# Will this change to a Trainium2 kernel pass its check?

The kernel runs 3 model parts in a row (sdxl, openelm, qwen317) on the 8 cores of one Trainium2 chip. It is written with Tile and Bass and kept as a source tree under src/, which a build step joins into one file. The check builds it, runs it in the instruction-level simulator with the race detector on, and compares the outputs with a reference. The source before the change passes.

## The change

~~~diff
--- a/src/common/exchange.py
+++ b/src/common/exchange.py
@@ -43,13 +43,23 @@
         self._broadcast(name, src, dst, critical, repeat=pattern)
     def scatter(self, name, src, pattern, dst=None, critical=True):
         self._broadcast(name, src, dst, critical, rearrange=pattern)
-    def swap(self, name, src):
+    def swap(self, name, src, critical=True):
         dst, sem, local = self.k.tile(name)[:], self.sems[name], self.local.pop()
         for arm in self.k.tc.SwitchCoreId([mybir.EngineType.Pool], n=128):
             peer = get_cc_xor_peer_info(arm.logical, 1)
             engines = bin(peer.peer_dma_mask).count("1")
             self.cc.remote_dma(dst, src, remote_sem=sem, local_sem=local, pid=peer.peer_pid, routing_id=peer.peer_routing_id, dma_engine_mask=peer.peer_dma_mask)
-        self._announce(name, engines, local, engines, src, dst)
+        self._announce(name, engines, local, engines, src, dst, critical)
+    def to_same_parity(self, name, src):
+        dst, sem, local, total = self.k.tile(name), self.sems[name], self.local.pop(), 0
+        for arm in self.k.tc.SwitchCoreId([mybir.EngineType.Pool], n=128):
+            slot, total = dst[:, arm.logical % CORES // 2], 0
+            for x in (2, 4, 6):
+                peer = get_cc_xor_peer_info(arm.logical, x)
+                self.cc.remote_dma(slot, src, remote_sem=sem, local_sem=local, pid=peer.peer_pid, routing_id=peer.peer_routing_id, dma_engine_mask=peer.peer_dma_mask)
+                total += bin(peer.peer_dma_mask).count("1")
+            self.k.nc.gpsimd.tensor_copy(slot, src)
+        self._announce(name, total, local, total, src, dst[:], critical=False)
     def to_first(self, name, src):
         dst, sem = self.k.tile(name)[0 : src.shape[0]], self.sems[name]
         for arm in self.k.tc.SwitchCoreId([mybir.EngineType.Pool], n=128):
--- a/src/common/rows.py
+++ b/src/common/rows.py
@@ -16,6 +16,13 @@
             for j in range(2):
                 rhs = right[j][:, c * half : (c + 1) * half]
                 k.nc.tensor.matmul(ps[64 * j : 64 * j + 64, :], left, rhs, start=i == 0 and more != "rest", stop=i == len(steps) - 1 and more != "first")
+def both(k, outs, steps, lhs, w):
+    for c, ps in enumerate(outs):
+        n_cols = ps.shape[-1]
+        for i, n in enumerate(steps):
+            for who in range(2):
+                rhs = w(n)[:, c * n_cols : (c + 1) * n_cols]
+                k.nc.tensor.matmul(ps[64 * who : 64 * who + 64, :], lhs(n, who), rhs, start=i == 0, stop=i == len(steps) - 1)
 def turned(k, columns):
     rows = columns[0].shape[0]
     ps = k.bank("tr", [P, len(columns), rows], BF16)
--- a/src/common/stream.py
+++ b/src/common/stream.py
@@ -4,8 +4,8 @@
         return [(out, src)]
     return [(out[:, m], src[:, m]) for m in range(src.shape[1])]
 SHORT = {
-    "s_wcq01", "s_wup0", "s_wup1", "s_wdown0", "o_wo0", "o_wo1", "o_wo2", "o_wgate0", "o_wgate1", "o_wup1", "o_wdown0",
-    "q_wgate1", "q_wgate2", "q_wgate3", "q_wgate4",
+    "s_wcq1", "s_wco1", "s_wgate0", "s_wup1", "s_wdown0", "s_wdown1", "o_wq0", "o_wo1", "o_wo2", "o_wgate1", "o_wup0",
+    "o_wup1", "o_wdown0", "o_wdown1", "q_wgate1", "q_wgate2", "q_wgate3", "q_wgate4",
 }
 class Stream:
     def __init__(self, k, loads, depth=12):
--- a/src/openelm/plan.py
+++ b/src/openelm/plan.py
@@ -13,12 +13,12 @@
     region("o_pick", [2, 64], F32, "start", "q_ffn"),
 ]
 WEIGHTS = [
-    *[region(f"o_wq{n}", [2, 3, 768], BF16, "s_ln3", "o_qkv", "s_ffn1") for n in range(2)],
+    *[region(f"o_wq{n}", [2, 3, 768], BF16, ("s_cq", "s_ln3")[n], "o_qkv", ("s_cq", "s_ffn1")[n]) for n in range(2)],
     region("o_wkv", [2, 4, 3, 192], BF16, "s_ln3", "o_qkv", "s_ffn1"),
-    *[region(f"o_wo{n}", [2, 1536], BF16, ("s_ln3", "s_red1")[n // 2], "o_wo", ("s_ffn1", "s_red1")[n // 2]) for n in range(3)],
+    *[region(f"o_wo{n}", [2, 1536], BF16, "s_ln3", "o_wo", "s_ffn1") for n in range(3)],
     *[region(f"o_wgate{c}", [2, 3, 448], BF16, "s_red1", "q_ffn") for c in range(2)],
     *[region(f"o_wup{c}", [2, 3, 448], BF16, "o_kv", "q_ffn", "o_attn") for c in range(2)],
-    *[region(f"o_wdown{n}", [2, 1536], BF16, "o_in", "q_ffn", ("o_attn", "o_ffn0")[n]) for n in range(2)],
+    *[region(f"o_wdown{n}", [2, 1536], BF16, ("o_kv", "o_in")[n], "q_ffn", ("o_attn", "o_ffn0")[n]) for n in range(2)],
 ]
 WORK = [
     *[region(f"o_rms{n}_small", [8], F32, s, s) for n, s in ((1, "o_in"), (2, "o_wo"))],
--- a/src/schedule.py
+++ b/src/schedule.py
@@ -21,8 +21,7 @@
 from src.sdxl.plan import REGIONS, USES
 LOADS = [
     "s_wk", "s_wv", "s_mem", "s_wq", "s_wo", "s_wckv",
-    *[f"s_w{n}{j}{part}" for n in ("cq", "co") for part in range(2) for j in range(2)],
-    *[f"s_w{n}{j}" for n in ("gate", "up", "down") for j in range(2)],
+    *[f"s_w{n}{j}" for n in ("cq", "co", "gate", "up", "down") for j in range(2)],
     "o_wq0", "o_wq1", "o_wkv", "o_wo0", "o_wo1", "o_wo2", *[f"o_w{n}{c}" for n in ("gate", "up", "down") for c in range(2)],
     *[f"q_wgate{j}" for j in range(6)], *[f"q_wup{j}" for j in range(6)], *[f"q_wdown{n}{m}" for n in range(2) for m in range(6)],
 ]
@@ -39,7 +38,7 @@
     consts.early(k, cfg.EPS)
     qkv.prepare(k)
     load.pad(k)
-    k.exchange.open(sends=19)
+    k.exchange.open(sends=21)
     consts.moves(k)
     consts.sums(k)
     small = vectors.load(k) + load.own_rows(k)
@@ -66,7 +65,7 @@
     resume(k, "s_oproj", behind=issued)
     oproj.self_out(k, x1)
     k.exchange.settle()
-    at(k, "s_cq")
+    resume(k, "s_cq", early=True)
     crossattn.queries(k)
     at(k, "s_cattn")
     crossattn.attend(k)
--- a/src/sdxl/ckv.py
+++ b/src/sdxl/ckv.py
@@ -15,18 +15,18 @@
     chain(nc, ps[:], ((memT[:, kt, :], w[:, :, kt, :]) for kt in range(cfg.SRC_KT)))
     own = k.tile("s_ckv")
     nc.vector.tensor_copy(own[:], ps[:])
-    k.exchange.gather("s_ckv_all", own[:].rearrange("p t c -> p (t c)"), "R p c -> S p R c", dst=k.tile("s_ckv_all")[:].rearrange("p r t c -> p r (t c)"), critical=False)
+    k.exchange.to_same_parity("s_ckv_all", own[:])
 def values(k):
     nc, V, flat = k.nc, k.tile("s_Vc"), k.tile("s_cv")
-    nc.vector.tensor_copy(flat[:].rearrange("p (r c) -> p r c", r=8), k.tile("s_ckv_all")[:, :, 1, :])
+    nc.vector.tensor_copy(flat[:].rearrange("p (r c) -> p r c", r=4), k.tile("s_ckv_all")[:, :, 1, :])
     nc.vector.tensor_copy(V[:, :, 0:64], flat[:].rearrange("p (h e) -> p h e", e=64))
 def flatten(k):
     k.nc.gpsimd.memset(k.tile("s_Vc")[:, :, 64:65], 1.0)
-    k.nc.scalar.copy(k.tile("s_ck")[:].rearrange("p (r c) -> p r c", r=8), k.tile("s_ckv_all")[:, :, 0, :])
+    k.nc.scalar.copy(k.tile("s_ck")[:].rearrange("p (r c) -> p r c", r=4), k.tile("s_ckv_all")[:, :, 0, :])
     values(k)
-def turn(k, half):
-    ps, lo = k.bank("tr", [P, 5, P], BF16), 5 * half
+def turn(k):
+    ps = k.bank("tr", [P, 5, P], BF16)
     for t in range(5):
-        k.nc.tensor.transpose(ps[:, t, :], k.tile("s_ck")[:, (lo + t) * P : (lo + t + 1) * P], k.ident[:])
-    k.nc.scalar.copy(k.tile("s_kcT")[:, lo : lo + 5, :], ps[:])
+        k.nc.tensor.transpose(ps[:, t, :], k.tile("s_ck")[:, t * P : (t + 1) * P], k.ident[:])
+    k.nc.scalar.copy(k.tile("s_kcT")[:], ps[:])
 
--- a/src/sdxl/config.py
+++ b/src/sdxl/config.py
@@ -15,9 +15,11 @@
 SCALE = 0.125
 ALL = ("core_a", "core_b", "hbm")
 GROUP = ("core_a", "core_b")
+BY_PARITY = ("hbm", "core_a", "core_b")
 SPEC = {
     "sdxl_w_q": (None, GROUP), "sdxl_w_k": (None, GROUP), "sdxl_w_v": (None, GROUP),
-    "sdxl_w_o": (GROUP, None), "sdxl_w_ck": (None, ALL), "sdxl_w_cv": (None, ALL),
+    "sdxl_w_o": (GROUP, None), "sdxl_w_ck": (None, BY_PARITY), "sdxl_w_cv": (None, BY_PARITY),
+    "sdxl_w_cq": (None, "hbm"), "sdxl_w_co": ("hbm", None),
     "sdxl_w_gate": (None, ALL), "sdxl_b_gate": (ALL,), "sdxl_w_up": (None, ALL), "sdxl_b_up": (ALL,),
     "sdxl_w_down": (ALL, None),
 }
--- a/src/sdxl/crossattn.py
+++ b/src/sdxl/crossattn.py
@@ -1,25 +1,25 @@
 from src.common.core import ACT, ALU, BF16, P, X
 from src.common.order import warm
-from src.common.rows import project, strides, tiles, transposed
+from src.common.rows import both, strides, tiles, transposed
 from src.sdxl import ckv
 from src.sdxl import config as cfg
-from src.sdxl.oproj import ORDER, row_banks, square
+from src.sdxl.oproj import ORDER, row_banks
 def queries(k):
-    nc, h2T, qc, outs = k.nc, k.tile("s_h2T"), k.tile("s_qc"), row_banks(k)
+    nc, qc, outs = k.nc, k.tile("s_qc"), row_banks(k)
     ckv.flatten(k)
-    weight = lambda n, j: square(k, "cq", *n)[:, j * cfg.SPLIT : (j + 1) * cfg.SPLIT]
-    project(k, outs, ORDER, lambda n: h2T[:, n[1], 64 * n[0] : 64 * n[0] + 64], weight, cfg.SPLIT, between=lambda: ckv.turn(k, 0))
+    ckv.turn(k)
+    warm(k, 4)
+    hT = [k.tile("s_h2T"), k.tile("s_h2T_peer")]
+    both(k, outs, ORDER, lambda n, who: hT[who][:, n[1], 64 * n[0] : 64 * n[0] + 64], lambda n: k.tile(f"s_wcq{n[0]}")[:, n[1], :])
     nc.vector.tensor_scalar_mul(qc[:, 0:320], outs[0], cfg.SCALE)
     nc.vector.tensor_scalar_mul(qc[:, 320:640], outs[1], cfg.SCALE)
-    ckv.turn(k, 1)
     transposed(k, k.tile("s_qcT"), tiles(qc, 5))
 def scores(k, s):
     nc, qcT, kcT, pc, cmax = k.nc, k.tile("s_qcT"), k.tile("s_kcT"), k.tile("s_Pc"), k.tile("s_cmax")
     view = k.bank("wide_row", [P, 2, 512])[:].rearrange("p a (m q) -> p (a m) q", q=P)
+    rows = slice(64 * s, 64 * s + 64)
     for m in range(5):
-        for j in range(2):
-            rows, cols = slice(64 * s, 64 * s + 64), slice(64 * j, 64 * j + 64)
-            nc.tensor.matmul(view[cols, m, :], qcT[rows, m, cols], kcT[rows, 5 * j + m, :], start=True, stop=True)
+        nc.tensor.matmul(view[:, m, :], qcT[rows, m, :], kcT[rows, m, :], start=True, stop=True)
     nc.vector.tensor_reduce(out=cmax[:, 5 * s : 5 * s + 5], in_=view[:, 0:5, :], axis=X, op=ALU.max, negate=True)
     for m in range(5):
         n = 5 * s + m
@@ -32,9 +32,7 @@
 def mix(k, s):
     nc, pcT, V, ps = k.nc, k.tile("s_PcT"), k.tile("s_Vc"), k.bank("acc", [P, 5, 65])
     for m in range(5):
-        for j in range(2):
-            cols = slice(64 * j, 64 * j + 64)
-            nc.tensor.matmul(ps[cols, m, :], pcT[:, 5 * s + m, cols], V[:, 10 * j + 2 * m + s, :], start=True, stop=True)
+        nc.tensor.matmul(ps[:, m, :], pcT[:, 5 * s + m, :], V[:, 2 * m + s, :], start=True, stop=True)
     r = k.tile("s_crec")[:, 5 * s : 5 * s + 5]
     nc.vector.reciprocal(r, ps[:, :, 64])
     out = k.tile("s_mixc")[:].rearrange("p (m s e) -> p s m e", m=5, s=2)[:, s, :, :]
--- a/src/sdxl/load.py
+++ b/src/sdxl/load.py
@@ -27,11 +27,9 @@
     out["s_wo"] = [(lambda t: t[:, 0:2, :], tiled(w("o")[0:256, :])), (lambda t: t[64:128, 2, :], w("o")[256:320, :])]
     for j in range(2):
         rows = slice(j * cfg.SPLIT, (j + 1) * cfg.SPLIT)
-        for name in ("gate", "up"):
+        for name in ("cq", "gate", "up"):
             out[f"s_w{name}{j}"] = [(whole, blocked(w(name)[rows, :], 5))]
-        for name in ("cq", "co"):
-            for part, ms in enumerate((slice(0, 2), slice(2, 5))):
-                out[f"s_w{name}{j}{part}"] = [(whole, blocked(w(name)[rows, :], 5)[:, ms, :])]
+        out[f"s_wco{j}"] = [(whole, blocked(w("co"), 5)[:, (slice(0, 2), slice(2, 5))[j], :])]
     for n, rows in enumerate((slice(0, 384), slice(384, 640))):
         out[f"s_wdown{n}"] = [(whole, tiled(w("down")[rows, :]))]
     return out
--- a/src/sdxl/oproj.py
+++ b/src/sdxl/oproj.py
@@ -26,14 +26,22 @@
     for lo, hi in ((0, 2), (2, 5)):
         ps, part = turned(k, strides(h2, 5)[lo:hi]), slice(lo, hi)
         affine(k, view(h2T)[:, part], view(ps), gain[:, part], bias[:, part], view(tmp)[:, part])
-def square(k, name, j, m):
-    part = int(m > 1)
-    return k.tile(f"s_w{name}{j}{part}")[:, m - 2 * part, :]
+    k.exchange.swap("s_h2T_peer", h2T[:])
+def cross_products(k, outs, who, **kw):
+    mT = k.tile("s_mixcT")
+    weight = lambda m, j: k.tile(f"s_wco{int(m > 1)}")[:, m if m < 2 else m - 2, j * cfg.SPLIT : (j + 1) * cfg.SPLIT]
+    project(k, outs, range(5), lambda m: mT[:, m, 64 * who : 64 * who + 64], weight, cfg.SPLIT, **kw)
 def cross_out(k):
-    mT, outs = k.tile("s_mixcT"), row_banks(k)
-    weight = lambda n, j: square(k, "co", *n)[:, j * cfg.SPLIT : (j + 1) * cfg.SPLIT]
-    project(k, outs, ORDER, lambda n: mT[:, n[1], 64 * n[0] : 64 * n[0] + 64], weight, cfg.SPLIT, bias="sdxl_b_co")
-    for out, ps, x in zip(halves(k.tile("s_x2")), outs, halves(k.tile("s_x1"))):
-        k.nc.vector.tensor_add(out, ps, x)
+    nc, xp, theirs = k.nc, k.tile("s_xp"), row_banks(k)
+    cross_products(k, theirs, 1)
+    for engine, out, ps in zip("va", halves(xp), theirs):
+        k.copy(engine, out, ps)
+    k.exchange.swap("s_xp_peer", xp[:], critical=False)
+    outs = row_banks(k)
+    cross_products(k, outs, 0, bias="sdxl_b_co", more="first")
+    warm(k, 4)
+    for out, ps, got, x in zip(halves(k.tile("s_x2")), outs, halves(k.tile("s_xp_peer")), halves(k.tile("s_x1"))):
+        nc.tensor.matmul(ps, k.ident[:], got, start=False, stop=True)
+        nc.vector.tensor_add(out, ps, x)
 ORDER = [(j, m) for m in range(5) for j in range(2)]
 
--- a/src/sdxl/plan.py
+++ b/src/sdxl/plan.py
@@ -36,10 +36,10 @@
     region("s_mem", [2048], BF16, "start", "s_ckv"),
     region("s_wckv", [2, 16, 160], BF16, "start", "s_ckv"),
     region("s_wo", [3, 1280], BF16, "start", "s_attn"),
-    *[region(f"s_wcq{j}{part}", [2 + part, 1280], BF16, "start", "s_cq", ("s_attn", "s_oproj")[j * part]) for j in range(2) for part in range(2)],
-    *[region(f"s_wco{j}{part}", [2 + part, 1280], BF16, "s_attn", "s_co", "s_oproj") for j in range(2) for part in range(2)],
-    *[region(f"s_w{n}{j}", [5, 640], BF16, "s_oproj", "o_wo") for n in ("gate", "up") for j in range(2)],
-    *[region(f"s_wdown{n}", [3 - n, 1280], BF16, "s_cq", "o_ffn0", ("s_cq", "s_ffn1")[n]) for n in range(2)],
+    *[region(f"s_wcq{j}", [5, 640], BF16, "start", "s_cq", "s_attn") for j in range(2)],
+    *[region(f"s_wco{n}", [2 + n, 1280], BF16, "s_attn", "s_co", "s_oproj") for n in range(2)],
+    *[region(f"s_w{n}{j}", [5, 640], BF16, "s_oproj", "o_wo", None if (n, j) == ("gate", 0) else "s_cq") for n in ("gate", "up") for j in range(2)],
+    *[region(f"s_wdown{n}", [3 - n, 1280], BF16, "s_cq", "o_ffn0") for n in range(2)],
 ]
 WORK = [
     *[region(f"s_xt{t}", [1280], BF16, "start", "s_ln1") for t in range(2)],
@@ -57,14 +57,15 @@
     *[region(f"s_op{par}", [4, 320], BF16, "s_attn", "s_oproj") for par in range(2)],
     region("s_own_rows", [2, 2, 128], BF16, "start", "s_oproj"),
     region("s_memT", [16, 128], BF16, "s_qkv", "s_ckv"),
-    region("s_ckv", [2, 160], BF16, "s_ckv", "s_cq"),
-    *[region(f"s_c{n}", [1280], BF16, "s_cq", "s_cq") for n in "kv"],
-    region("s_kcT", [10, 128], BF16, "s_cq", "s_cattn"),
-    region("s_Vc", [20, 65], BF16, "s_cq", "s_cattn"),
+    region("s_ckv", [2, 160], BF16, "s_ckv", "s_ln3"),
+    *[region(f"s_c{n}", [640], BF16, "s_cq", "s_cq") for n in "kv"],
+    region("s_kcT", [5, 128], BF16, "s_cq", "s_cattn"),
+    region("s_Vc", [10, 65], BF16, "s_cq", "s_cattn"),
     *[region(f"s_x{n}", [640], F32, a, b) for n, a, b in ((1, "s_oproj", "s_co"), (2, "s_co", "q_in"))],
     region("s_ln2_small", [32], F32, "s_oproj", "s_oproj"),
     region("s_h2", [640], BF16, "s_oproj", "s_oproj"),
-    region("s_h2T", [5, 128], BF16, "s_oproj", "s_cq"),
+    region("s_h2T", [5, 128], BF16, "s_oproj", "s_ln3"),
+    region("s_xp", [640], BF16, "s_co", "s_ln3"),
     region("s_qc", [640], BF16, "s_cq", "s_cq"),
     region("s_qcT", [5, 128], BF16, "s_cq", "s_cattn"),
     region("s_cmax", [10], F32, "s_cattn", "s_cattn"),
@@ -87,12 +88,14 @@
     region("s_begun0", [320], F32, "s_ln3", "q_in"),
     region("s_y0", [320], BF16, "o_ffn0", "q_ffn"),
 ]
-BUFFERS = [region(name, [n], BF16, "start", "end") for name, n in (("x_a", 3072), ("x_b", 3072), ("x_c", 2560), ("x_d", 3072), ("x_e", 3072), ("x_f", 2560), ("x_g", 3072))]
+BUFFERS = [region(name, [n], BF16, "start", "end") for name, n in (("x_a", 3072), ("x_b", 3072), ("x_c", 2560), ("x_d", 3072), ("x_e", 3072), ("x_f", 2560), ("x_g", 3072), ("x_h", 1280))]
 REGIONS = CONSTANTS + SMALL + WEIGHTS + WORK + BUFFERS
 USES = [
     use("s_kv_peer", "x_f", [1418], "start", "s_attn"),
     use("s_op_all", "x_a", [8, 320], "start", "s_oproj"),
-    use("s_ckv_all", "x_b", [8, 2, 160], "start", "s_cattn"),
+    use("s_ckv_all", "x_b", [4, 2, 160], "start", "s_cattn"),
+    use("s_h2T_peer", "x_h", [5, 128], "start", "s_cq"),
+    use("s_xp_peer", "x_h", [640], "start", "s_co", 640),
     *[use(f"s_h3T_all1{half}", "x_d", [8, 160], "s_oproj", "s_ffn1", 1280 * half) for half in range(2)],
     use("s_h3T_all0", "x_c", [8, 320], "s_oproj", "o_wo"),
     use("s_part_all1", "x_a", [8, 320], "s_cq", "s_red1"),
~~~

## Review

The diff adds to_same_parity and gives swap a critical argument in src/common/exchange.py, and raises open(sends=19) to 21 in src/schedule.py. This read asks how that file hands out the local semaphores popped by sends, what _announce does with critical=False, and which wait a reader of a received tile such as s_ckv_all or s_h2T_peer gets.

~~~text
$ cat -n src/common/exchange.py | sed -n '1,75p'
1	from concourse import mybir
2	from concourse.replica_groups import get_cc_xor_peer_info
3	from src.common.core import CORES
4	GROUPS = [list(range(CORES))]
5	PIECES = {"s_op_all": 2, "s_part_all1": 2, "s_part_all0": 2, "q_part_all": 2}
6	class Exchange:
7	    def __init__(self, k):
8	        self.k, self.block, self.cc, self.sems, self.flying, self.sent, self.arrivals = k, None, None, {}, [], {}, []
9	        self.waits = []
10	    def open(self, sends):
11	        uses = self.k.arena.uses.values()
12	        names = [f"{u.name}:{n}" if n else u.name for u in uses for n in range(PIECES.get(u.name, 1))]
13	        tiles = [self.k.tile(n) for n in dict.fromkeys(u.buffer for u in uses)]
14	        self.block = self.k.tc.collective(replica_groups=GROUPS, shared_outs=[t[:] for t in tiles], sems=len(names) + sends)
15	        self.cc = self.block.__enter__()
16	        self.sems, self.local = dict(zip(names, self.cc.sems)), list(self.cc.sems[len(names) :])
17	    def settle(self, count=None):
18	        now, self.flying = (self.flying, []) if count is None else (self.flying[:count], self.flying[count:])
19	        for name, local, inc, src in now:
20	            assert self.k.arena.regions[name].last >= self.k.arena.now, f"{name} is gone, its packets may not be"
21	            self.sent[local] = self.cc.wait_inc(local, inc, acquire_for_writing=[src], block_collective=True)
22	            self.waits.append(self.sent[local].ins)
23	    def gates(self, early=False):
24	        waits, self.arrivals = self.arrivals, []
25	        sent = [self.sent.get(local, arrival) for local, arrival in waits]
26	        return sent, sent if early else [arrival for _, arrival in waits]
27	    def close(self):
28	        self.settle()
29	        assert not self.local, f"{len(self.local)} sends less than planned"
30	        self.block.__exit__(None, None, None)
31	    def _broadcast(self, name, src, dst, critical, **form):
32	        dst, local = self.k.tile(name)[:] if dst is None else dst, self.local.pop()
33	        inc = self.cc.remote_dma_broadcast_einops(dst, src, remote_sem=self.sems[name], local_sem=local, **form)
34	        self._announce(name, inc, local, self.k.nc.gpsimd.remote_dma_broadcast_local_sem_inc, src, dst, critical)
35	    def _announce(self, name, inc, local, local_inc, src, dst, critical=True):
36	        source = next(n for n, t in self.k.tiles.items() if t.tensor.name == src.tensor.name)
37	        self.flying.append((source, local, local_inc, src))
38	        arrival = self.cc.wait_inc(self.sems[name], inc, acquire=[dst])
39	        self.waits.append(arrival.ins)
40	        if critical:
41	            self.arrivals.append((local, arrival))
42	    def gather(self, name, src, pattern, dst=None, critical=True):
43	        self._broadcast(name, src, dst, critical, repeat=pattern)
44	    def scatter(self, name, src, pattern, dst=None, critical=True):
45	        self._broadcast(name, src, dst, critical, rearrange=pattern)
46	    def swap(self, name, src):
47	        dst, sem, local = self.k.tile(name)[:], self.sems[name], self.local.pop()
48	        for arm in self.k.tc.SwitchCoreId([mybir.EngineType.Pool], n=128):
49	            peer = get_cc_xor_peer_info(arm.logical, 1)
50	            engines = bin(peer.peer_dma_mask).count("1")
51	            self.cc.remote_dma(dst, src, remote_sem=sem, local_sem=local, pid=peer.peer_pid, routing_id=peer.peer_routing_id, dma_engine_mask=peer.peer_dma_mask)
52	        self._announce(name, engines, local, engines, src, dst)
53	    def to_first(self, name, src):
54	        dst, sem = self.k.tile(name)[0 : src.shape[0]], self.sems[name]
55	        for arm in self.k.tc.SwitchCoreId([mybir.EngineType.Pool], n=128):
56	            rank = arm.logical % CORES
57	            if rank:
58	                peer = get_cc_xor_peer_info(arm.logical, rank)
59	                self.cc.remote_dma(dst[:, rank, :], src, remote_sem=sem, pid=peer.peer_pid, routing_id=peer.peer_routing_id, dma_engine_mask=peer.peer_dma_mask)
60	            else:
61	                peers = [get_cc_xor_peer_info(arm.logical + r, r) for r in range(1, CORES)]
62	                self.k.nc.gpsimd.tensor_copy(dst[:, 0, :], src)
63	                self.cc.wait_inc(sem, sum(bin(p.peer_dma_mask).count("1") for p in peers), acquire=[dst])
~~~

Exchange pops one local semaphore per swap, gather or scatter (to_first pops none), settle() waits on it and asserts that the source region still lives, and gates() holds arrivals with critical=True alone. New uses of s_h2T_peer and s_xp_peer go through it. This read follows at(k, "s_cq") turned into resume(k, "s_cq", early=True) in src/schedule.py: where do the sends, settle() calls and resume steps lie around s_oproj to o_in?

~~~text
$ cat -n src/schedule.py | sed -n '22,101p'
22	LOADS = [
23	    "s_wk", "s_wv", "s_mem", "s_wq", "s_wo", "s_wckv",
24	    *[f"s_w{n}{j}{part}" for n in ("cq", "co") for part in range(2) for j in range(2)],
25	    *[f"s_w{n}{j}" for n in ("gate", "up", "down") for j in range(2)],
26	    "o_wq0", "o_wq1", "o_wkv", "o_wo0", "o_wo1", "o_wo2", *[f"o_w{n}{c}" for n in ("gate", "up", "down") for c in range(2)],
27	    *[f"q_wgate{j}" for j in range(6)], *[f"q_wup{j}" for j in range(6)], *[f"q_wdown{n}{m}" for n in range(2) for m in range(6)],
28	]
29	def at(k, stage):
30	    k.arena.now = AT[stage]
31	    k.stream.pump()
32	def resume(k, stage, early=False, behind=None):
33	    k.stream.gate([[*gate, *filter(None, [behind])] for gate in k.exchange.gates(early)])
34	    at(k, stage)
35	def sdxl(k):
36	    load.columns(k)
37	    k.find_index()
38	    load.x_tiles(k)
39	    consts.early(k, cfg.EPS)
40	    qkv.prepare(k)
41	    load.pad(k)
42	    k.exchange.open(sends=19)
43	    consts.moves(k)
44	    consts.sums(k)
45	    small = vectors.load(k) + load.own_rows(k)
46	    k.later = o_load.rope_inputs(k) + o_load.mask_inputs(k) + o_load.gains(k)
47	    k.nc.gpsimd.tensor_copy(k.tile("s_cols32")[:], k.tile("s_cols")[:])
48	    k.stream.pump(until="s_wq")
49	    k.stream.small = small
50	    k.arena.set_banks(tr=(0, 1, 6, 7), warm=(5,))
51	    at(k, "s_ln1")
52	    k.stream.flush()
53	    warm(k, 20)
54	    ln1.run(k)
55	    at(k, "s_qkv")
56	    k.arena.set_banks(tr=(0, 1), mm=(2, 3, 4, 5), acc=(6, 7), stat=(7,), row=(2, 3, 4, 5), wide_row=(2, 4), warm=(6,))
57	    qkv.run(k)
58	    at(k, "s_attn")
59	    selfattn.attend(k)
60	    k.arena.now = AT["s_ckv"]
61	    ckv.project(k)
62	    issued = k.nc.gpsimd.memset(k.tile("mark")[:], 0.0)
63	    k.exchange.settle(2)
64	    x1 = oproj.begin(k)
65	    warm(k, 2)
66	    resume(k, "s_oproj", behind=issued)
67	    oproj.self_out(k, x1)
68	    k.exchange.settle()
69	    at(k, "s_cq")
70	    crossattn.queries(k)
71	    at(k, "s_cattn")
72	    crossattn.attend(k)
73	    at(k, "s_co")
74	    oproj.cross_out(k)
75	    at(k, "s_ln3")
76	    ffn.norm_and_gather(k)
77	    resume(k, "s_ffn1")
78	    k.arena.set_banks(tr=(0, 1), mm=(4, 5, 2, 3), wide=(6,), stat=(7,), warm=(7,))
79	    o_load.rope(k)
80	    o_load.mask(k)
81	    q_inputs.place(k)
82	    ffn.keep(k, 0, ffn.begin(k, 0, "mm", more=False))
83	    y1 = ffn.begin(k, 1, "wide")
84	    warm(k, 7)
85	    ffn.critical(k, "mm")
86	    resume(k, "s_red1")
87	    k.arena.set_banks(tr=(0, 1), mm=(2, 3, 6), bg=(4, 5), wide=(6, 3), acc=(7,), stat=(7,), warm=(7,))
88	    k.filler.add(ffn.background(k, 0, "bg"))
89	    k.filler.take(4)
90	    warm(k, 1)
91	    ffn.reduce(k, 1, y1)
92	    ffn.send_out(k, 1)
93	def openelm(k):
94	    k.arena.now = AT["o_in"]
95	    o_load.pad(k)
96	    k.stream.pump()
97	    ffn.store(k, 1)
98	    k.nc.gpsimd.memset(k.tile("o_V")[:, :, :, 64:65], 1.0)
99	    o_inputs.run(k)
100	    at(k, "o_qkv")
101	    o_qkv.run(k)
~~~

The schedule calls oproj.self_out, to which the diff adds the swap of s_h2T, at line 67, settle() at 68, then stage s_cq; cross_out sits at 74 and resume("s_ffn1") at 77. The diff also edits SHORT and the sixth region field, so this read asks how src/common/stream.py orders loads, what SHORT, depth and gate() mean, and whether gated loads could queue ahead of waits that they need.

~~~text
$ cat -n src/common/stream.py | sed -n '1,70p'
1	from src.common.order import after
2	def by_block(out, src):
3	    if len(src.shape) < 3 or src.ap[1][0] == src.shape[-1]:
4	        return [(out, src)]
5	    return [(out[:, m], src[:, m]) for m in range(src.shape[1])]
6	SHORT = {
7	    "s_wcq01", "s_wup0", "s_wup1", "s_wdown0", "o_wo0", "o_wo1", "o_wo2", "o_wgate0", "o_wgate1", "o_wup1", "o_wdown0",
8	    "q_wgate1", "q_wgate2", "q_wgate3", "q_wgate4",
9	}
10	class Stream:
11	    def __init__(self, k, loads, depth=12):
12	        self.k, self.todo, self.count, self.gates, self.small = k, list(loads), 0, [], []
13	        self.sections = []
14	        self.sems = [k.tc.alloc_semaphore(f"stream{n}") for n in range(depth)]
15	    def gate(self, gates):
16	        self.gates = gates
17	    def start(self, small=3):
18	        k, (name, parts) = self.k, self.todo.pop(0)
19	        tile, sem = k.tile(name), self.sems[self.count % len(self.sems)]
20	        self.count += 1
21	        pieces = [piece for part, src in parts for piece in by_block(part(tile), src)]
22	        with k.tc.tile_critical(name=f"load_{name}", done={(sem, 16 * len(pieces)): [tile]}) as section:
23	            for part, src in pieces:
24	                kw = {"max_dma_last_dim": 1600} if name in SHORT else {}
25	                k.nc.sync.dma_start(out=part, in_=src, **kw).then_inc(sem, 16)
26	        self.sections = [*self.sections[1 - len(self.sems) :], section]
27	        for inst in self.gates[0] if self.gates else ():
28	            after(k.tc, section, inst.ins, "the stream pauses for an exchange")
29	        self.gates = self.gates[-1:]
30	        for _ in range(min(small, len(self.small))):
31	            self.small.pop(0)()
32	    def flush(self):
33	        while self.small:
34	            self.small.pop(0)()
35	    def pump(self, until=None):
36	        k = self.k
37	        while self.todo and k.arena.regions[self.todo[0][0]].load <= k.arena.now:
38	            name = self.todo[0][0]
39	            self.start()
40	            if name == until:
41	                break
~~~

Stream.pump loads in LOADS order once the region's load stage has come, and once gate() has been called, the next section is put after the first list of gates and later ones after the last; sems are reused after 12 loads. The diff adds buffer x_h, shrinks s_ckv_all in x_b and moves the ends of s_ckv and s_h2T and adds s_xp. This read of src/sdxl/plan.py asks which later uses share x_a to x_h, and at what stages.

~~~text
$ cat -n src/sdxl/plan.py | sed -n '28,107p'
28	]
29	SMALL = [
30	    region("s_cols", [2, 10], BF16, "start", "s_qkv"),
31	    region("s_cols32", [2, 10], F32, "start", "s_qkv"),
32	    region("s_xown", [1280], BF16, "start", "s_oproj"),
33	]
34	WEIGHTS = [
35	    *[region(f"s_w{n}", [10, 320], BF16, "start", "s_qkv") for n in "qkv"],
36	    region("s_mem", [2048], BF16, "start", "s_ckv"),
37	    region("s_wckv", [2, 16, 160], BF16, "start", "s_ckv"),
38	    region("s_wo", [3, 1280], BF16, "start", "s_attn"),
39	    *[region(f"s_wcq{j}{part}", [2 + part, 1280], BF16, "start", "s_cq", ("s_attn", "s_oproj")[j * part]) for j in range(2) for part in range(2)],
40	    *[region(f"s_wco{j}{part}", [2 + part, 1280], BF16, "s_attn", "s_co", "s_oproj") for j in range(2) for part in range(2)],
41	    *[region(f"s_w{n}{j}", [5, 640], BF16, "s_oproj", "o_wo") for n in ("gate", "up") for j in range(2)],
42	    *[region(f"s_wdown{n}", [3 - n, 1280], BF16, "s_cq", "o_ffn0", ("s_cq", "s_ffn1")[n]) for n in range(2)],
43	]
44	WORK = [
45	    *[region(f"s_xt{t}", [1280], BF16, "start", "s_ln1") for t in range(2)],
46	    *[region(f"s_xn{t}", [1280], BF16, "s_ln1", "s_ln1") for t in range(2)],
47	    *[region(f"s_ln1_small{t}", [32], F32, "s_ln1", "s_ln1") for t in range(2)],
48	    region("s_hT", [10, 256], BF16, "s_ln1", "s_qkv"),
49	    region("s_QT", [3, 256], BF16, "s_qkv", "s_attn"),
50	    region("s_kv", [1418], BF16, "start", "s_attn"),
51	    *[region(f"s_P{n}", [512], BF16, "s_attn", "s_attn") for n in range(4)],
52	    *[region(f"s_PT{n}", [4, 128], BF16, "s_attn", "s_attn") for n in range(4)],
53	    region("s_nmax", [10], F32, "s_attn", "s_attn"),
54	    region("s_rec", [10], F32, "s_attn", "s_attn"),
55	    region("s_mix", [2, 320], BF16, "s_attn", "s_attn"),
56	    *[region(f"s_mixT{par}", [3, 128], BF16, "s_attn", "s_attn") for par in range(2)],
57	    *[region(f"s_op{par}", [4, 320], BF16, "s_attn", "s_oproj") for par in range(2)],
58	    region("s_own_rows", [2, 2, 128], BF16, "start", "s_oproj"),
59	    region("s_memT", [16, 128], BF16, "s_qkv", "s_ckv"),
60	    region("s_ckv", [2, 160], BF16, "s_ckv", "s_cq"),
61	    *[region(f"s_c{n}", [1280], BF16, "s_cq", "s_cq") for n in "kv"],
62	    region("s_kcT", [10, 128], BF16, "s_cq", "s_cattn"),
63	    region("s_Vc", [20, 65], BF16, "s_cq", "s_cattn"),
64	    *[region(f"s_x{n}", [640], F32, a, b) for n, a, b in ((1, "s_oproj", "s_co"), (2, "s_co", "q_in"))],
65	    region("s_ln2_small", [32], F32, "s_oproj", "s_oproj"),
66	    region("s_h2", [640], BF16, "s_oproj", "s_oproj"),
67	    region("s_h2T", [5, 128], BF16, "s_oproj", "s_cq"),
68	    region("s_qc", [640], BF16, "s_cq", "s_cq"),
69	    region("s_qcT", [5, 128], BF16, "s_cq", "s_cattn"),
70	    region("s_cmax", [10], F32, "s_cattn", "s_cattn"),
71	    region("s_crec", [10], F32, "s_cattn", "s_cattn"),
72	    region("s_Pc", [10, 128], BF16, "s_cattn", "s_cattn"),
73	    region("s_PcT", [10, 128], BF16, "s_cattn", "s_cattn"),
74	    region("s_mixc", [640], BF16, "s_cattn", "s_cattn"),
75	    region("s_mixcT", [5, 128], BF16, "s_cattn", "s_co"),
76	    region("s_ln2_t", [5, 128], F32, "s_oproj", "s_oproj"),
77	    region("s_ln3_t", [10, 32], F32, "s_ln3", "s_ln3"),
78	    region("s_ln3_small", [32], F32, "s_ln3", "s_ln3"),
79	    region("s_h3", [640], BF16, "s_ln3", "s_ln3"),
80	    *[region(f"s_h3T{n}", [10, 32 if n == "0" else 16], BF16, "s_ln3", "s_red1") for n in ("10", "11", "0")],
81	    *[region(f"s_act{n}", [256], BF16, "s_ffn1", "o_wo") for n in range(5)],
82	    region("s_hid1", [5, 256], BF16, "s_ffn1", "s_ffn1"),
83	    region("s_hid0", [5, 256], BF16, "s_red1", "o_ffn0"),
84	    *[region(f"s_part1{half}", [4, 320], BF16, "s_ffn1", "o_qkv") for half in range(2)],
85	    *[region(f"s_part0{half}", [4, 320], BF16, "s_red1", "q_in") for half in range(2)],
86	    region("s_y1", [320], BF16, "s_red1", "o_red0"),
87	    region("s_begun0", [320], F32, "s_ln3", "q_in"),
88	    region("s_y0", [320], BF16, "o_ffn0", "q_ffn"),
89	]
90	BUFFERS = [region(name, [n], BF16, "start", "end") for name, n in (("x_a", 3072), ("x_b", 3072), ("x_c", 2560), ("x_d", 3072), ("x_e", 3072), ("x_f", 2560), ("x_g", 3072))]
91	REGIONS = CONSTANTS + SMALL + WEIGHTS + WORK + BUFFERS
92	USES = [
93	    use("s_kv_peer", "x_f", [1418], "start", "s_attn"),
94	    use("s_op_all", "x_a", [8, 320], "start", "s_oproj"),
95	    use("s_ckv_all", "x_b", [8, 2, 160], "start", "s_cattn"),
96	    *[use(f"s_h3T_all1{half}", "x_d", [8, 160], "s_oproj", "s_ffn1", 1280 * half) for half in range(2)],
97	    use("s_h3T_all0", "x_c", [8, 320], "s_oproj", "o_wo"),
98	    use("s_part_all1", "x_a", [8, 320], "s_cq", "s_red1"),
99	    use("s_part_all0", "x_b", [8, 320], "s_co", "q_in"),
100	    use("s_y_all1", "x_f", [8, 320], "s_oproj", "o_attn"),
101	    use("s_y_all0", "x_f", [8, 320], "o_wo", "end"),
102	]
~~~

The lines showed that s_part_all0 takes x_b from s_co while s_ckv_all holds it to s_cattn; in the diff s_ckv, s_h2T and s_xp end at s_ln3. cross_out leaves the s_xp send in flying before line 76 calls ffn.norm_and_gather. This read of src/sdxl/ffn.py asks where flying sends are settled in and after that stage, and which gates they give.

~~~text
$ cat -n src/sdxl/ffn.py | sed -n '1,70p'
1	from src.common import mlp, pipeline
2	from src.common.core import ACT, P
3	from src.common.linear import chain
4	from src.common.norms import layer_norm_pair
5	from src.common.order import warm
6	from src.common.rows import halves, strides, turned
7	from src.common.vectors import bias_row, column
8	from src.sdxl import config as cfg
9	def norm_and_gather(k):
10	    x2, h3 = k.tile("s_x2"), k.tile("s_h3")
11	    layer_norm_pair(k, halves(h3), halves(x2), cfg.EPS, "s_ln3", lambda: warm(k, 3), lambda: warm(k, 6))
12	    turn = turned(k, strides(h3, 5))[:].rearrange("p m (j h r q) -> p (m j) h r q", j=2, h=2, r=2)
13	    tmp = k.tile("s_ln3_t")
14	    view = lambda ap: ap.rearrange("p k (h q) -> p k h q", q=16)
15	    for name, halves_of in (("10", slice(0, 1)), ("11", slice(1, 2)), ("0", slice(0, 2))):
16	        own, par, n = k.tile(f"s_h3T{name}"), int(name[0]), 16 * (halves_of.stop - halves_of.start)
17	        gain, bias = (column(k, f"sdxl_{v}_m", "vectors5").unsqueeze(2).to_broadcast([P, 10, n]) for v in "gb")
18	        k.nc.vector.tensor_mul(view(tmp[:, :, 0:n]), turn[:, :, halves_of, par, :], view(gain))
19	        k.nc.vector.tensor_add(own[:], tmp[:, :, 0:n], bias)
20	        k.exchange.gather(f"s_h3T_all{name}", own[:].rearrange("p k n -> p (k n)"), "R p c -> S p R c", critical=par == 1)
21	    k.exchange.settle()
22	def hidden(k, par, half=None):
23	    hT = k.tile("s_h3T_all0" if half is None else f"s_h3T_all1{half}")
24	    lo, tokens = (0, 256) if half is None else (128 * half, 128)
25	    own = lambda t: t[..., lo : lo + tokens]
26	    rhs = lambda n: hT[:, :, 16 * n : 16 * n + 16] if half is not None else hT[:, :, n * 32 : (n + 1) * 32].rearrange("p r (h q) -> p h r q", h=2)
27	    weight = lambda i, n, cols: k.tile(f"s_w{('gate', 'up')[i]}{n % 2}")[:, n // 2, cols]
28	    acts, bias = [own(k.tile(f"s_act{n}")) for n in range(5)], tuple(column(k, f"sdxl_b_{n}") for n in ("gate", "up"))
29	    return k.tile(f"s_hid{par}")[:, :, lo : lo + tokens], tokens, cfg.KT, rhs, weight, range(0, cfg.HID, P), ACT.Gelu_apprx_tanh, acts, bias
30	def down(k, par, half):
31	    hid, part = k.tile(f"s_hid{par}"), k.tile(f"s_part{par}{half}")
32	    lhs = lambda mt: hid[:, mt, half * P : (half + 1) * P]
33	    rhs = lambda c, mt: k.tile(f"s_wdown{mt // 3}")[:, mt % 3, c * 320 : (c + 1) * 320]
34	    return [part[:, j, :] for j in range(4)], lhs, rhs, cfg.HT, cfg.QUARTER
35	def critical(k, banks):
36	    names = ["s_h3T_all10", "s_hid1", *(f"s_w{n}{j}" for n in ("gate", "up", "down") for j in range(2))]
37	    firsts = [hidden(k, 1, half) for half in range(2)]
38	    parts = [(k.tile(f"s_part1{half}"), half, down(k, 1, half)) for half in range(2)]
39	    pipeline.mlp(k, banks, [k.whole(n) for n in dict.fromkeys(names)], k.tile("s_hid1"), [k.tile(f"s_act{n}") for n in range(5)], firsts, parts)
40	    for half in range(2):
41	        send_part(k, 1, half)
42	    k.exchange.settle()
43	def send_part(k, par, half):
44	    name = (f"s_part_all{par}", f"s_part_all{par}:1")[half]
45	    dst = k.tile(f"s_part_all{par}")[64 * half : 64 * half + 64, :, :]
46	    k.exchange.scatter(name, k.tile(f"s_part{par}{half}")[:], "R (S q) j c -> S (j q) R c", dst=dst, critical=par == 1)
47	def begin(k, par, group, more=True):
48	    ps, x2, row = k.bank(group, [P, cfg.QUARTER]), k.tile("s_x2"), bias_row(k, "sdxl_b_down")
49	    for jj in range(2):
50	        k.nc.tensor.matmul(ps[:], k.spread[:, 2 * par + jj, :], x2[:, jj * 320 : (jj + 1) * 320], start=jj == 0, stop=False)
51	    for j4 in range(4):
52	        k.nc.tensor.matmul(ps[32 * j4 : 32 * j4 + 32, :], k.ones[0:1, 0:32], row[:, j4 * 320 : (j4 + 1) * 320], start=False, stop=not more)
53	    return ps
54	def keep(k, par, ps):
55	    k.nc.scalar.copy(k.tile(f"s_begun{par}")[:], ps[:])
56	def reduce(k, par, ps=None):
57	    got, y, begun = k.tile(f"s_part_all{par}"), k.tile(f"s_y{par}"), ps is not None
58	    ps = ps if begun else k.bank("wide", [P, cfg.QUARTER])
59	    chain(k.nc, ps[:], ((k.by_piece[:], got[:, r, :]) for r in range(8)), first=not begun)
60	    if begun:
61	        k.nc.vector.tensor_copy(y[:], ps[:])
62	    else:
63	        k.nc.vector.tensor_add(y[:], ps[:], k.tile(f"s_begun{par}")[:])
64	def send_out(k, par):
65	    k.exchange.to_first(f"s_y_all{par}", k.tile(f"s_y{par}")[:])
66	def store(k, par, engines="s"):
67	    every = k.tile(f"s_y_all{par}")
68	    rows = k.outs[0].rearrange("(h s q r) n -> r h q s n", h=2, s=8, r=2)
69	    for j4 in range(4):
70	        for half in range(2):
~~~

Line 21 of ffn.py settles all flying sends in s_ln3, so s_xp with last stage s_ln3 meets the assert at exchange.py line 20; gates then hold arrivals of s_h3T_all10 and 11. Hunks in oproj.py split cross_out over two row_banks calls. This read asks what row_banks, self_out and ORDER do.

~~~text
$ cat -n src/sdxl/oproj.py | sed -n '1,42p'
1	from src.common.core import P
2	from src.common.linear import chain
3	from src.common.norms import layer_norm_pair
4	from src.common.order import warm
5	from src.common.rows import affine, halves, project, strides, turned
6	from src.common.vectors import column
7	from src.sdxl import config as cfg
8	def row_banks(k):
9	    return [k.bank("row", [P, 320])[:] for _ in range(2)]
10	def begin(k):
11	    outs, x = row_banks(k), k.tile("s_xown")
12	    own = lambda n, j: x[0:64, j * cfg.SPLIT : (j + 1) * cfg.SPLIT]
13	    project(k, outs, [0], lambda n: k.tile("regroup")[0:64, :], own, cfg.SPLIT, bias="sdxl_b_o", more="first")
14	    return outs
15	def self_out(k, outs):
16	    nc, got, place, x1 = k.nc, k.tile("s_op_all"), k.tile("s_own_rows"), k.tile("s_x1")
17	    for c, out in enumerate(outs):
18	        chain(nc, out, ((place[:, r % 2, c, :], got[:, r, :]) for r in range(8)), first=False)
19	    h2, h2T = k.tile("s_h2"), k.tile("s_h2T")
20	    layer_norm_pair(k, halves(h2), outs, cfg.EPS, "s_ln2", lambda: warm(k, 3), lambda: warm(k, 6), True)
21	    for out, ps in zip(halves(x1), outs):
22	        nc.scalar.copy(out, ps)
23	    view, tmp = (lambda t: t[:].rearrange("p m (j i) -> p m j i", j=2)), k.tile("s_ln2_t")
24	    wide = lambda column: column.rearrange("p (m j) -> p m j", j=2).unsqueeze(3).to_broadcast([P, 5, 2, 64])
25	    gain, bias = (wide(column(k, f"sdxl_{n}_c", "vectors5")) for n in "gb")
26	    for lo, hi in ((0, 2), (2, 5)):
27	        ps, part = turned(k, strides(h2, 5)[lo:hi]), slice(lo, hi)
28	        affine(k, view(h2T)[:, part], view(ps), gain[:, part], bias[:, part], view(tmp)[:, part])
29	def square(k, name, j, m):
30	    part = int(m > 1)
31	    return k.tile(f"s_w{name}{j}{part}")[:, m - 2 * part, :]
32	def cross_out(k):
33	    mT, outs = k.tile("s_mixcT"), row_banks(k)
34	    weight = lambda n, j: square(k, "co", *n)[:, j * cfg.SPLIT : (j + 1) * cfg.SPLIT]
35	    project(k, outs, ORDER, lambda n: mT[:, n[1], 64 * n[0] : 64 * n[0] + 64], weight, cfg.SPLIT, bias="sdxl_b_co")
36	    for out, ps, x in zip(halves(k.tile("s_x2")), outs, halves(k.tile("s_x1"))):
37	        k.nc.vector.tensor_add(out, ps, x)
38	ORDER = [(j, m) for m in range(5) for j in range(2)]
~~~

The lines showed that row_banks takes two banks of group row, and that self_out ends with affine writes of h2T, to which the swap is appended; schedule.py settles it at line 68. The diff drops square and renames the s_wcq and s_wco tiles, and exchange.waits and stream.sections lack a reader so far. This grep asks who uses them and where tiles, uses and banks are placed.

~~~text
$ grep -rnE '\.sections|exchange\.waits|\.waits|s_wc[qo]|square\(|project\(|def copy|def bank|def region|def use|class Arena|def tile\(|"s_c(q|o|attn)"|def after|def warm|def set_banks|x_[bh]"' src
src/sdxl/ckv.py:12:def project(k):
src/sdxl/crossattn.py:10:    weight = lambda n, j: square(k, "cq", *n)[:, j * cfg.SPLIT : (j + 1) * cfg.SPLIT]
src/sdxl/crossattn.py:11:    project(k, outs, ORDER, lambda n: h2T[:, n[1], 64 * n[0] : 64 * n[0] + 64], weight, cfg.SPLIT, between=lambda: ckv.turn(k, 0))
src/sdxl/plan.py:4:def region(name, shape, dtype, first, last, load=None):
src/sdxl/plan.py:6:def use(name, buffer, shape, first, last, at=0):
src/sdxl/plan.py:39:    *[region(f"s_wcq{j}{part}", [2 + part, 1280], BF16, "start", "s_cq", ("s_attn", "s_oproj")[j * part]) for j in range(2) for part in range(2)],
src/sdxl/plan.py:40:    *[region(f"s_wco{j}{part}", [2 + part, 1280], BF16, "s_attn", "s_co", "s_oproj") for j in range(2) for part in range(2)],
src/sdxl/plan.py:42:    *[region(f"s_wdown{n}", [3 - n, 1280], BF16, "s_cq", "o_ffn0", ("s_cq", "s_ffn1")[n]) for n in range(2)],
src/sdxl/plan.py:60:    region("s_ckv", [2, 160], BF16, "s_ckv", "s_cq"),
src/sdxl/plan.py:61:    *[region(f"s_c{n}", [1280], BF16, "s_cq", "s_cq") for n in "kv"],
src/sdxl/plan.py:62:    region("s_kcT", [10, 128], BF16, "s_cq", "s_cattn"),
src/sdxl/plan.py:63:    region("s_Vc", [20, 65], BF16, "s_cq", "s_cattn"),
src/sdxl/plan.py:64:    *[region(f"s_x{n}", [640], F32, a, b) for n, a, b in ((1, "s_oproj", "s_co"), (2, "s_co", "q_in"))],
src/sdxl/plan.py:67:    region("s_h2T", [5, 128], BF16, "s_oproj", "s_cq"),
src/sdxl/plan.py:68:    region("s_qc", [640], BF16, "s_cq", "s_cq"),
src/sdxl/plan.py:69:    region("s_qcT", [5, 128], BF16, "s_cq", "s_cattn"),
src/sdxl/plan.py:70:    region("s_cmax", [10], F32, "s_cattn", "s_cattn"),
src/sdxl/plan.py:71:    region("s_crec", [10], F32, "s_cattn", "s_cattn"),
src/sdxl/plan.py:72:    region("s_Pc", [10, 128], BF16, "s_cattn", "s_cattn"),
src/sdxl/plan.py:73:    region("s_PcT", [10, 128], BF16, "s_cattn", "s_cattn"),
src/sdxl/plan.py:74:    region("s_mixc", [640], BF16, "s_cattn", "s_cattn"),
src/sdxl/plan.py:75:    region("s_mixcT", [5, 128], BF16, "s_cattn", "s_co"),
src/sdxl/plan.py:90:BUFFERS = [region(name, [n], BF16, "start", "end") for name, n in (("x_a", 3072), ("x_b", 3072), ("x_c", 2560), ("x_d", 3072), ("x_e", 3072), ("x_f", 2560), ("x_g", 3072))]
src/sdxl/plan.py:95:    use("s_ckv_all", "x_b", [8, 2, 160], "start", "s_cattn"),
src/sdxl/plan.py:98:    use("s_part_all1", "x_a", [8, 320], "s_cq", "s_red1"),
src/sdxl/plan.py:99:    use("s_part_all0", "x_b", [8, 320], "s_co", "q_in"),
src/sdxl/oproj.py:13:    project(k, outs, [0], lambda n: k.tile("regroup")[0:64, :], own, cfg.SPLIT, bias="sdxl_b_o", more="first")
src/sdxl/oproj.py:29:def square(k, name, j, m):
src/sdxl/oproj.py:34:    weight = lambda n, j: square(k, "co", *n)[:, j * cfg.SPLIT : (j + 1) * cfg.SPLIT]
src/sdxl/oproj.py:35:    project(k, outs, ORDER, lambda n: mT[:, n[1], 64 * n[0] : 64 * n[0] + 64], weight, cfg.SPLIT, bias="sdxl_b_co")
src/schedule.py:61:    ckv.project(k)
src/schedule.py:69:    at(k, "s_cq")
src/schedule.py:71:    at(k, "s_cattn")
src/schedule.py:73:    at(k, "s_co")
src/schedule.py:107:    o_attn.project(k)
src/schedule.py:141:    o_ffn.store(k, 1, "sa", behind=[*k.exchange.waits, *k.stream.sections])
src/common/stages.py:2:    "start", "s_ln1", "s_qkv", "s_attn", "s_ckv", "s_oproj", "s_cq", "s_cattn", "s_co", "s_ln3", "s_ffn1",
src/common/arena.py:51:class Arena:
src/common/arena.py:61:    def tile(self, name):
src/common/arena.py:64:    def set_banks(self, **groups):
(55 lines in all)
~~~

The grep named src/common/arena.py lines 51 to 64 as the place of tiles and banks, src/schedule.py line 141 as the one reader of exchange.waits and stream.sections printed, and no leftover s_wcq or s_wco user outside the hunks among the 40 of 55 lines shown. This read asks how arena.py places regions by first and last stage, and how uses of one buffer and banks are shared.

~~~text
$ cat -n src/common/arena.py | sed -n '1,80p'
1	from concourse import mybir
2	from src.common.stages import ORDER
3	SBUF_BYTES = 191 * 1024
4	BANKS = 8
5	BANK_BYTES = 2048
6	SIZES = {mybir.dt.float32: 4, mybir.dt.bfloat16: 2}
7	class Region:
8	    def __init__(self, name, shape, dtype, first, last, load=None):
9	        self.name, self.shape, self.dtype, self.first, self.last, self.offset = name, shape, dtype, first, last, None
10	        self.load = first if load is None else load
11	        size = SIZES[dtype]
12	        for n in shape[1:]:
13	            size *= n
14	        self.bytes = -(-size // 32) * 32
15	    def meets(self, other):
16	        return self.first <= other.last and other.first <= self.last
17	class Use:
18	    def __init__(self, name, buffer, shape, first, last, at=0):
19	        self.name, self.buffer, self.shape, self.first, self.last, self.at, self.size = name, buffer, shape, first, last, at, 1
20	        for n in shape:
21	            self.size *= n
22	    def view(self, tile):
23	        dims = "abcd"[: len(self.shape)]
24	        sizes = dict(zip(dims, self.shape))
25	        return tile[:, self.at : self.at + self.size].rearrange(f"p ({' '.join(dims)}) -> p {' '.join(dims)}", **sizes)
26	    def meets(self, other):
27	        apart = self.at >= other.at + other.size or other.at >= self.at + self.size
28	        return self.buffer == other.buffer and not apart and self.first <= other.last and other.first <= self.last
29	WEIGHTS = [(1, 1), (1, 0.5), (0.5, 0.5), (2, 1), (1, 2), (0, 1), (1, 0), (0.25, 0.5), (0.5, 1)]
30	def pack(regions, capacity=SBUF_BYTES):
31	    for n, (a, b) in enumerate(WEIGHTS):
32	        try:
33	            return place(sorted(regions, key=lambda r: -(r.bytes**a) * (r.last - r.first + 1) ** b), capacity)
34	        except MemoryError as e:
35	            if n == len(WEIGHTS) - 1:
36	                raise e
37	def place(regions, capacity):
38	    placed = []
39	    for r in regions:
40	        busy = sorted((o.offset, o.offset + o.bytes) for o in placed if o.meets(r))
41	        at = 0
42	        for lo, hi in busy:
43	            if at + r.bytes <= lo:
44	                break
45	            at = max(at, hi)
46	        if at + r.bytes > capacity:
47	            raise MemoryError(f"no room for {r.name} ({r.bytes} bytes, stages {r.first} to {r.last}) at {at}")
48	        r.offset = at
49	        placed.append(r)
50	    return {r.name: r for r in regions}
51	class Arena:
52	    def __init__(self, sbuf, psum, regions, uses):
53	        self.sbuf, self.psum, self.regions, self.now, self.serial = sbuf, psum, pack(regions), 0, 0
54	        self.banks, self.turn, self.uses = {}, {}, {u.name: u for u in uses}
55	        for u in uses:
56	            for other in uses:
57	                assert u is other or not u.meets(other), f"{u.name} and {other.name} meet in {u.buffer}"
58	    def check(self, name):
59	        r = self.uses[name] if name in self.uses else self.regions[name]
60	        assert r.first <= self.now <= r.last, f"{name} is planned for {ORDER[r.first]} to {ORDER[r.last]}, not {ORDER[self.now]}"
61	    def tile(self, name):
62	        r = self.regions[name]
63	        return self.sbuf.tile(list(r.shape), r.dtype, name=name, offset=r.offset)
64	    def set_banks(self, **groups):
65	        self.banks, self.turn = groups, dict.fromkeys(groups, 0)
66	    def bank(self, group, shape, dtype=mybir.dt.float32):
67	        choice = self.banks[group]
68	        first = choice[self.turn[group] % len(choice)]
69	        self.turn[group] += 1
70	        self.serial += 1
71	        return self.psum.tile(list(shape), dtype, name=f"{group}_{self.serial}", offset=first * BANK_BYTES)
~~~

arena.py packs regions afresh by stage overlap and asserts that no two uses of one buffer overlap in both bytes and stages; the diff puts s_xp_peer at offset 640, clear of s_h2T_peer. Open hazards: pool counts in to_same_parity taken from the last arm over x of 2, 4 and 6, repeated local_sem use, and block_collective order. This grep asks where get_cc_xor_peer_info and peer_dma_mask, from the diff's to_same_parity, stand and where remote_dma and wait_inc are defined.

~~~text
$ grep -rnE 'def get_cc_xor_peer_info|peer_dma_mask|def remote_dma|def wait_inc|block_collective|acquire_for_writing' lib/concourse
(library or docs, not printed)
~~~

The grep put get_cc_xor_peer_info at lib/concourse/replica_groups.py line 551 with the mask field at 536, and a build-time message about block_collective waits at lib/concourse/open_sends.py line 656. This read asks what open_sends.py refuses around line 656, since to_same_parity leaves three sends open where one gather stood.

~~~text
$ cat -n lib/concourse/open_sends.py | sed -n '590,668p'
(library or docs, not printed)
~~~

Three switches enter, to_same_parity and two swaps. This grep asks where every swap, scatter, gather, to_first and settle stands in src, to see what is still flying.

~~~text
$ grep -rnE 'settle\(|exchange\.(swap|scatter|gather|to_first|open|close)|no_reset|dma_reset|ring_reset|REBASE|collective\(' src
src/sdxl/selfattn.py:49:    k.exchange.scatter(name, k.tile(f"s_op{par}")[:], "R (S q) j c -> S (j q) R c", dst=dst)
src/sdxl/selfattn.py:73:    k.exchange.settle()
src/sdxl/ckv.py:18:    k.exchange.gather("s_ckv_all", own[:].rearrange("p t c -> p (t c)"), "R p c -> S p R c", dst=k.tile("s_ckv_all")[:].rearrange("p r t c -> p r (t c)"), critical=False)
src/sdxl/ffn.py:20:        k.exchange.gather(f"s_h3T_all{name}", own[:].rearrange("p k n -> p (k n)"), "R p c -> S p R c", critical=par == 1)
src/sdxl/ffn.py:21:    k.exchange.settle()
src/sdxl/ffn.py:42:    k.exchange.settle()
src/sdxl/ffn.py:46:    k.exchange.scatter(name, k.tile(f"s_part{par}{half}")[:], "R (S q) j c -> S (j q) R c", dst=dst, critical=par == 1)
src/sdxl/ffn.py:65:    k.exchange.to_first(f"s_y_all{par}", k.tile(f"s_y{par}")[:])
src/sdxl/qkv.py:28:    k.exchange.swap("s_kv_peer", kv[:])
src/qwen317/inputs.py:34:    k.exchange.gather("q_hT_all", hT[:].rearrange("p n q -> p (n q)"), "R p c -> S p R c")
src/qwen317/ffn.py:29:        k.exchange.scatter(name, src, "R (S q) j c -> S (j q) R c", dst=k.tile("q_part_all")[64 * n : 64 * n + 64, :, :])
src/qwen317/ffn.py:38:    k.exchange.to_first("q_y_all", y[:])
src/schedule.py:42:    k.exchange.open(sends=19)
src/schedule.py:63:    k.exchange.settle(2)
src/schedule.py:68:    k.exchange.settle()
src/schedule.py:112:    k.exchange.settle(2)
src/schedule.py:115:    k.exchange.settle(3)
src/schedule.py:126:    k.exchange.settle()
src/schedule.py:133:    q_ffn.run(k, lambda: (k.filler.drain(), o_ffn.send_parts(k, 1)), lambda: k.exchange.to_first("o_y_all0", k.tile("o_y0")[0:64]))
src/schedule.py:140:    k.exchange.to_first("o_y_all1", k.tile("o_y1")[0:64])
src/schedule.py:155:        k.exchange.close()
src/common/exchange.py:14:        self.block = self.k.tc.collective(replica_groups=GROUPS, shared_outs=[t[:] for t in tiles], sems=len(names) + sends)
src/common/exchange.py:17:    def settle(self, count=None):
src/common/exchange.py:28:        self.settle()
src/openelm/attn.py:51:    k.exchange.settle()
src/openelm/attn.py:56:        k.exchange.gather(f"o_h2T_all{half}", hT[:].rearrange("p n q -> p (n q)"), "R p c -> S p R c", critical=half == 0)
src/openelm/ffn.py:24:    k.exchange.scatter(f"o_part_all{half}", part[:], "R (S q) j c -> S (j q) R c", dst=k.tile(f"o_part_all{half}")[0:64, :, :], critical=half == 0)
src/openelm/qkv.py:37:    k.exchange.gather("o_kvT_all", kvT[:, 0:96], "R p c -> S p R c")
src/openelm/qkv.py:43:    k.exchange.settle()
~~~

The grep showed that no settle stands between swap s_xp_peer and the gather at ffn.py line 20, nor between ckv.project's send and the swap in self_out except settle(2) at schedule.py line 63. It also showed to_first calls after the settle at 126 with scatters flying. This read of open_sends.py from its top asks when Bacc resets the rings and which sends and waits count.

~~~text
$ cat -n lib/concourse/open_sends.py | sed -n '1,80p'
(library or docs, not printed)
~~~

The hazard of ring resets stays open. The mask counts and the SBUF packing were not worked through either. The question for the check: does the build accept the order of sends, resets and local waits?

## Verdict

1. The change splits cross-attention by core parity: to_same_parity replaces the s_ckv gather, and swaps carry s_h2T and s_xp.
2. Buffers: s_xp_peer starts at 640 in x_h, where s_h2T_peer [5, 128] ends, so they are apart. x_b passes from s_ckv_all (s_cattn) to s_part_all0 (s_co, plan.py:95-99); its scatter likely follows h3T arrivals from every core, which follow the reads of s_ckv_all.
3. Counts: each name has its own semaphore, and each swap, gather or scatter pops its own local one, to_first none (exchange.py:16, 32, 47, 53-63); two added swaps match 19 to 21. The totals come from the last arm; equal mask widths are likely, not read.
4. Sources: schedule.py:68 settles s_ckv and s_h2T, ffn.py:21 settles s_xp in s_ln3, its last stage, so the assert at exchange.py:20 holds.
5. Gates: early=True makes loads wait for the local completion of h2T (exchange.py:23-26, stream.py:27-29); no cycle is visible.
6. Packing: arena.py:30-50 repacks; wcq and wco halve, which likely outweighs x_h and o_wq0. The packing stays open.
7. Heaviest risk: a ring reset while a send is still open. s_xp is open at ffn.py:20 and s_ckv at the h2T swap in program order. The passing source shows scatters in qwen317/ffn.py:29 before to_first at 38 with no settle( call printed between. Open, but weighed as likely harmless.

Forecast: passes.

## The check

~~~text
tile_stack_sdxl_openelm_qwen317.py: 37 modules, 1725 lines
Relative error of output 0 in the simulator: 5.060e-03
Relative error of output 1 in the simulator: 6.236e-03
Relative error of output 2 in the simulator: 7.332e-03
1 passed
~~~

## What the pass rests on

The check answered that the build takes the order of sends, resets and waits, without saying why. The diff places s_xp_peer at 640 of x_h, beside s_h2T_peer, and no message from a core to its peer after its queries was seen before the peer's s_xp send. This grep asks which lines of the changed src name s_h2T_peer, s_xp_peer or x_h.

~~~text
$ grep -rnE 's_h2T_peer|s_xp_peer|x_h"' src
src/sdxl/crossattn.py:12:    hT = [k.tile("s_h2T"), k.tile("s_h2T_peer")]
src/sdxl/plan.py:91:BUFFERS = [region(name, [n], BF16, "start", "end") for name, n in (("x_a", 3072), ("x_b", 3072), ("x_c", 2560), ("x_d", 3072), ("x_e", 3072), ("x_f", 2560), ("x_g", 3072), ("x_h", 1280))]
src/sdxl/plan.py:97:    use("s_h2T_peer", "x_h", [5, 128], "start", "s_cq"),
src/sdxl/plan.py:98:    use("s_xp_peer", "x_h", [640], "start", "s_co", 640),
src/sdxl/oproj.py:29:    k.exchange.swap("s_h2T_peer", h2T[:])
src/sdxl/oproj.py:39:    k.exchange.swap("s_xp_peer", xp[:], critical=False)
src/sdxl/oproj.py:43:    for out, ps, got, x in zip(halves(k.tile("s_x2")), outs, halves(k.tile("s_xp_peer")), halves(k.tile("s_x1"))):
~~~

This grep follows from cc.remote_dma in the swap of exchange.py and asks where lib/concourse/tile.py defines remote_dma, wait_inc and collective, and whether its lines speak of a receiver that must be ready or of shared_outs being written by a peer.

~~~text
$ grep -rnE 'def remote_dma|def wait_inc|def collective|shared_outs|receiver|peer' lib/concourse/tile.py
(library or docs, not printed)
~~~

The first grep showed crossattn.py line 12 naming s_h2T_peer, oproj.py lines 29 and 39 as the swaps into x_h, and line 43 naming s_xp_peer. The second pointed to wait_inc at lib/concourse/tile.py lines 727 to 773 with words on a buffer the peer has. This read asks whether a later send into the same bytes waits for the receiver's reads.

~~~text
$ cat -n lib/concourse/tile.py | sed -n '698,777p'
(library or docs, not printed)
~~~

The docstring answered that wait_inc with acquire= puts its core's later accesses of those buffers after the arrivals; the lines read did not show that a later send waits for the receiver's reads. The smallest test is to give s_xp_peer the bytes of s_h2T_peer, with stages that do not meet so that the assert in arena.py line 57 stays quiet. Does the race detector see the peer's second write against the reads in crossattn.queries?

The offset 640 in src/sdxl/plan.py line 98 keeps the peer's s_xp send off the bytes of s_h2T_peer. No message from a core to its pair peer was seen between its reads of s_h2T_peer in crossattn.queries and the peer's swap in cross_out; the peer sends once its own cross-attention is done. With s_xp_peer at offset 0 that remote write and these PE reads should be unordered, though arena.py sees stages s_cq and s_co apart and accepts the plan, and the race detector should report RaceCondition.

~~~diff
--- a/src/sdxl/plan.py
+++ b/src/sdxl/plan.py
@@ -95,7 +95,7 @@
     use("s_op_all", "x_a", [8, 320], "start", "s_oproj"),
     use("s_ckv_all", "x_b", [4, 2, 160], "start", "s_cattn"),
     use("s_h2T_peer", "x_h", [5, 128], "start", "s_cq"),
-    use("s_xp_peer", "x_h", [640], "start", "s_co", 640),
+    use("s_xp_peer", "x_h", [640], "s_co", "s_co"),
     *[use(f"s_h3T_all1{half}", "x_d", [8, 160], "s_oproj", "s_ffn1", 1280 * half) for half in range(2)],
     use("s_h3T_all0", "x_c", [8, 320], "s_oproj", "o_wo"),
     use("s_part_all1", "x_a", [8, 320], "s_cq", "s_red1"),
~~~

The build should accept the plan, and the run should stop with RaceCondition from the race detector on x_h: likely the peer's remote write of s_xp against matmul reads of s_h2T_peer in src/common/rows.py, in both.

~~~text
tile_stack_sdxl_openelm_qwen317.py: 37 modules, 1725 lines
E   concourse.bass_interp.WorkerRaceCondition: Worker process crashed during simulation: 1 (exit code 1), 2 (exit code 1), 4 (exit code 1), 5 (exit code 1), 7 (exit code 1), 8 (exit code 1)
E   Worker 1 raised bass_rust.RaceCondition: Multi-core race on x_h_143: prior op issued by core 0, current op issued by core 1 (detected on core 0)
E   WRITE(x_h_143) without proper synchronization with prior op READ(x_h_143) which is core 0 PE instruction #739, but this WRITE is only synchronized with core 0 PE instructions through #678.
E   Prior Instruction I-5798 :  PE Ldweights in=[dt.bfloat16@x_h_143_set:[[1280, 128], [1, 64]]] tile_size=(128, 64) tile_position=(0, 64)  layer=timed_kernel
E   Current Instruction I-1876 :  PL RemoteDMAHostgenTriggerAnt wait:S[monotonic_255]>=R[Pool_monotonic_255_cnt] out=[dt.bfloat16@x_h_143_set:[[1280, 128], [1, 640]]] in=[dt.bfloat16@s_xp_1845_set:[[640, 128], [1, 640]]] local_sem_update=SyncUpdate(sync_type='semaphore', id=157, ant_name='collective_41_88', update_mode='sem-add-imm', update_value=16, update_reg=None) dma_engine_masks=[65535] alu_ops=[0] n_srcs=[1] n_dsts=[1] dst_core_ids=[4] dst_routing_ids=[0] dst_write_sems=[121] dst_write_sem_names=['collective_5_88'] src_core_ids=[256] src_read_sems=[256] src_read_sem_names=['']  layer=timed_kernel
E   Prior READ AP: PhysicalAccessPattern(ap=[[1280, 128], [1, 64]], offset=0, dtype=dt.bfloat16, dynamic_ap_info=None, memref='x_h_143', memsetref='x_h_143_set', shape_register=None, bass_ap=None)
E   Current WRITE AP: PhysicalAccessPattern(ap=[[1280, 128], [1, 640]], offset=0, dtype=dt.bfloat16, dynamic_ap_info=None, memref='x_h_143', memsetref='x_h_143_set', shape_register=None, bass_ap=None)
E   Shadow view of prior READ:644
E   Shadow view of current WRITE:643
E   Prior Instruction Traceback:
E     File "test_sim_stack_sdxl_openelm_qwen317.py", line 1161, in test_tile_stack_sdxl_openelm_qwen317
E       _rtest()
E     File "test_sim_stack_sdxl_openelm_qwen317.py", line 867, in test_tile_stack_sdxl_openelm_qwen317
E       _ret = tile_stack_sdxl_openelm_qwen317_kernel(tc, ins, outs)
E     File "src/main.py:8, in tile_stack_sdxl_openelm_qwen317_kernel
E       schedule__run_all(tc, ins, outs)
E     File "src/schedule.py:151, in schedule__run_all
E       schedule__sdxl(k)
E     File "src/schedule.py:69, in schedule__sdxl
E       sdxl_crossattn__queries(k)
E     File "src/sdxl/crossattn.py:13, in sdxl_crossattn__queries
E       common_rows__both(k, outs, sdxl_oproj__ORDER, lambda n, who: hT[who][:, n[1], 64 * n[0] : 64 * n[0] + 64], lambda n: k.tile(f"s_wcq{n[0]}")[:, n[1], :])
E     File "src/common/rows.py:25, in common_rows__both
E       k.nc.tensor.matmul(ps[64 * who : 64 * who + 64, :], lhs(n, who), rhs, start=i == 0, stop=i == len(steps) - 1)
E   Current Instruction Traceback:
E     File "test_sim_stack_sdxl_openelm_qwen317.py", line 1161, in test_tile_stack_sdxl_openelm_qwen317
E       _rtest()
E     File "test_sim_stack_sdxl_openelm_qwen317.py", line 867, in test_tile_stack_sdxl_openelm_qwen317
E       _ret = tile_stack_sdxl_openelm_qwen317_kernel(tc, ins, outs)
E     File "src/main.py:8, in tile_stack_sdxl_openelm_qwen317_kernel
E       schedule__run_all(tc, ins, outs)
E     File "src/schedule.py:151, in schedule__run_all
E       schedule__sdxl(k)
E     File "src/schedule.py:73, in schedule__sdxl
E       sdxl_oproj__cross_out(k)
E     File "src/sdxl/oproj.py:39, in sdxl_oproj__cross_out
E       k.exchange.swap("s_xp_peer", xp[:], critical=False)
E     File "src/common/exchange.py:51, in swap
E       self.cc.remote_dma(dst, src, remote_sem=sem, local_sem=local, pid=peer.peer_pid, routing_id=peer.peer_routing_id, dma_engine_mask=peer.peer_dma_mask)
E     File "concourse/tile.py", line 1128, in remote_dma
E   (The other workers' errors are in this exception's `raised`, and on stderr.)
1 failed
~~~

## Why

In src/sdxl/plan.py, s_h2T_peer fills the first 640 elements of x_h and s_xp_peer starts at 640, so the peer's swap of s_xp writes bytes that crossattn.queries does not read; that version passed. With s_xp_peer at offset 0 and stage s_co alone, the build went through, but worker 1 raised RaceCondition: core 1's send from oproj.py line 39 was not synchronized with core 0's PE read of x_h for the matmul in rows.py line 25. Ring resets, send counts and packing were not tested apart.

To carry away: in these runs, stages that did not meet did not by themselves order a peer's write to shared bytes of x_h after the receiver's reads, whereas separate offsets held, as did x_b shared by s_ckv_all and s_part_all0 before and after the change.

Read before the verdict: src/common/exchange.py:1-75, src/schedule.py:22-101, src/common/stream.py:1-70, src/sdxl/plan.py:28-107, src/sdxl/ffn.py:1-70, src/sdxl/oproj.py:1-42, src/common/arena.py:1-80, lib/concourse/open_sends.py:590-668, lib/concourse/open_sends.py:1-80.
